# Will this change to a Trainium2 kernel pass its check?

The kernel runs 3 model parts in a row (granite350, mixerl, yuan) on the 8 cores of one Trainium2 chip. It is written with Tile and Bass and kept as a source tree under src/, which a build step joins into one file. The check builds it, runs it in the instruction-level simulator with the race detector on, and compares the outputs with a reference. The source before the change passes.

## The change

~~~diff
--- a/src/granite350/order.py
+++ b/src/granite350/order.py
@@ -29,7 +29,7 @@
     def first():
         mixer_fold.scale(S, nc, k)
         S.pool.wait(S.dve, S.dve.n)
-        blank(S, nc, k.y.y0, *k.y.y2)
+        blank(S, nc, k.y.y0)
     with k.beats.section("granite_early") as S:
         mlp.early(S, nc, k, (first, lambda: fold.scale(S, nc, k, 0)))
     ex.pair(g.got[mlp.rows(mlp.EARLY, True), :], g.part[mlp.rows(mlp.EARLY, False), :])
--- a/src/granite350/plan.py
+++ b/src/granite350/plan.py
@@ -30,8 +30,8 @@
         xs=[at(cell, f"xs{e}", [128, 8, 64]) for e, cell in enumerate(("xo", "part"))],
         xr=[ar.place(f"g_xr{e}", [128, 8, 64], BF, RECV + 28736 + 1024 * e) for e in range(2)],
         xT=[at("hT", "xT0", [128, 8, 128]), at("qT", "xT1", [128, 8, 128], at=2048)],
-        got=ar.place("g_got", [128, 1024], BF, RECV + 30784),
-        fr=ar.place("g_fr", [128, 1], F32, RECV + 32832),
+        got=ar.place("g_got", [128, 1024], BF, RECV),
+        fr=ar.place("g_fr", [128, 1], F32, RECV + 30784),
         fo=at("small2", "fo", [128, 1], F32, 448),
         sg=[at("p", f"sg{i}", [128, 512], F32, 2048 * i) for i in range(2)],
         hid=[at("mixN", f"hid{i}", [128, 512], at=1024 * i) for i in range(2)],
--- a/src/mixerl/channels.py
+++ b/src/mixerl/channels.py
@@ -3,7 +3,7 @@
 from src.common.types import ACT, BF, F32
 from src.mixerl import config as C
 from src.yuan import fold as yuan_fold
-NORM_BANKS = (4, 5, 0)
+NORM_BANKS = (4, 5, 4)
 def factors(S, nc, k):
     m, c = k.m, k.consts
     for j in range(C.TILES):
@@ -55,28 +55,26 @@
 def first(S, nc, k):
     m, c, ar = k.m, k.consts, k.arena
     k.hT_ready = {}
-    scaled = [yuan_fold.scale(S, nc, k, i) for i in (2, 3)]
+    scaled = yuan_fold.scale(S, nc, k, 3)
     factors(S, nc, k)
     norm(S, nc, k, C.FIRST)
+    S.dve.wait(S.act, scaled)
+    yuan_fold.add(S, nc, k, 3)
     up(S, nc, k, C.FIRST)
-    S.pe.wait(S.act, k.gelu_done[0])
-    norm(S, nc, k, C.LAST)
-    S.dve.wait(S.act, scaled[1])
-    for i in (2, 3):
-        yuan_fold.add(S, nc, k, i)
     for j in C.FIRST:
         down(S, nc, k, j)
     k.gelu_done = []
-    S.leave(S.pe, m.hT, c.ident, c.zeros, k.stream.tiles["m_up"], *ar.pairs[0:2], *m.hj)
+    S.leave(S.pe, m.hT, c.ident, c.zeros, k.stream.tiles["m_up"], *ar.pairs[0:2], *m.hj[0:2])
     S.leave(S.act, m.hT, m.gc, m.b_up, *ar.pairs[0:2])
-    S.leave(S.dve, m.x2full, m.hT, m.small, *ar.pairs[0:2], *m.hj)
+    S.leave(S.dve, m.x2full, m.hT, m.small, *ar.pairs[0:2], *m.hj[0:2])
     S.leave(S.pool, m.small, c.half)
 def last(S, nc, k):
-    m, ar = k.m, k.arena
-    k.hT_ready = {j: (S.act, 0) for j in C.LAST}
+    m, c, ar = k.m, k.consts, k.arena
+    norm(S, nc, k, C.LAST)
     up(S, nc, k, C.LAST)
     k.gelu_done = []
     nc.scalar.preload_act_table(ACT.Silu)
-    S.leave(S.pe, m.hT, m.gc, k.stream.tiles["m_up"], *ar.pairs[0:2])
+    S.leave(S.pe, m.hT, m.gc, c.ident, k.stream.tiles["m_up"], *ar.pairs[0:3], m.hj[2])
     S.leave(S.act, m.gc, m.b_up, *ar.pairs[0:2])
+    S.leave(S.dve, m.x2full, m.hT, m.small, m.hj[2], ar.pairs[2])
 
--- a/src/mixerl/order.py
+++ b/src/mixerl/order.py
@@ -24,6 +24,7 @@
     yuan_fold.section(k, 1, 2)
     with section("granite_late_down") as S:
         mlp.late_down(S, nc, k)
+    yuan_fold.section(k, 2, 3)
     ex.pair(g.got[mlp.rows(mlp.LATE, True), :], g.part[mlp.rows(mlp.LATE, False), :])
     warm.waiting(k, 6, 12)
     k.stream.batch("y_in6", sent=(m.x2b,))
@@ -32,15 +33,12 @@
     for j in C.FIRST:
         ex.scatter(m.got[j], m.part[j])
     k.stream.batch("y_in7", sent=m.part[0:2])
-    yuan_fold.section(k, 4, 6)
     with section("mixer_last") as S:
         channels.last(S, nc, k)
+    yuan_fold.section(k, 4, 5)
     warm.waiting(k, 7, 8)
-    with section("granite_late_output") as S:
-        mlp.output(S, nc, k, mlp.LATE)
-    for j in C.FIRST:
-        with section(f"mixer_output{j}") as S:
-            output.run(S, nc, k, j)
+    with section("mixer_output") as S:
+        output.first(S, nc, k)
     ex.gather_rows(m.y1[0], m.y1o[0])
     with section("yuan_pad") as S:
         yuan_hidden.pad_weights(S, nc, k)
@@ -48,6 +46,8 @@
     with section("mixer_down2") as S:
         channels.down(S, nc, k, 2)
     ex.scatter(m.got[2], m.part[2])
-    yuan_fold.section(k, 6, 8)
+    yuan_fold.section(k, 5, 8)
+    with section("granite_late_output") as S:
+        mlp.output(S, nc, k, mlp.LATE)
     warm.waiting(k, 7, 20)
 
--- a/src/mixerl/output.py
+++ b/src/mixerl/output.py
@@ -1,8 +1,18 @@
 from src.common import reduce
-def run(S, nc, k, j, bank=6):
+from src.common.types import ALU
+def first(S, nc, k, bank=6):
     m, c, ar = k.m, k.consts, k.arena
-    out = m.y1o[0][:, j, :] if j < 2 else m.y1o[1][:]
-    reduce.run(S, nc, c.ident, ar.bank(bank)[:, 0:128], [m.got[j][:, q, :] for q in range(8)], m.x2[:, j, :], out)
-    S.leave(S.pe, m.got[j], c.ident, ar.pairs[bank // 2])
-    S.leave(S.dve, m.x2, m.y1o[j // 2], ar.pairs[bank // 2])
+    out = ar.bank(bank)[:, 0:256]
+    for j in range(2):
+        for q in range(8):
+            last = nc.tensor.matmul(out[:, 128 * j : 128 * j + 128], lhsT=c.ident[:], rhs=m.got[j][:, q, :], start=j + q == 0, stop=j + q == 8)
+    S.dve.wait(S.pe, S.pe.mark(last))
+    S.dve.mark(nc.vector.tensor_tensor(m.y1o[0][:], out.rearrange("p (j f) -> p j f", j=2), m.x2[:, 0:2, :], op=ALU.add))
+    S.leave(S.pe, *m.got[0:2], c.ident, ar.pairs[bank // 2])
+    S.leave(S.dve, m.x2, m.y1o[0], ar.pairs[bank // 2])
+def last(S, nc, k, bank):
+    m, c, ar = k.m, k.consts, k.arena
+    reduce.run(S, nc, c.ident, ar.bank(bank)[:, 0:128], [m.got[2][:, q, :] for q in range(8)], m.x2[:, 2, :], m.y1o[1][:])
+    S.leave(S.pe, m.got[2], c.ident, ar.pairs[bank // 2])
+    S.leave(S.dve, m.x2, m.y1o[1], ar.pairs[bank // 2])
 
--- a/src/results.py
+++ b/src/results.py
@@ -1,7 +1,7 @@
 from src.yuan.config import UNITS
 def blank(S, nc, *tiles):
     for t in tiles:
-        S.pool.mark(nc.gpsimd.memset(t[:], 0.0))
+        S.pool.settle(nc.gpsimd.memset(t[:], 0.0))
         S.leave(S.pool, t)
 def store(k, outs):
     g, m, y, start = k.g, k.m, k.y, k.nc.sync.dma_start
--- a/src/yuan/hidden.py
+++ b/src/yuan/hidden.py
@@ -1,5 +1,6 @@
 from src.common.matmul import accumulate
 from src.common.types import ACT, ALU
+from src.results import blank
 from src.yuan import config as C
 from src.yuan import norm
 RING = (0, 1, 3)
@@ -17,6 +18,7 @@
         marks.append(accumulate(S, nc, out, [(w[i][:, q, a : a + n], m.yT[:, i, :]) for i in range(8)]))
     pad_units(S, nc, k)
     S.dve.wait(S.pool, S.pool.n)
+    blank(S, nc, *m.y2)
     for b, q in ((0, 0), (0, 1), (1, 0)):
         product(b, q)
     norm.factors(S, nc, k)
--- a/src/yuan/order.py
+++ b/src/yuan/order.py
@@ -7,7 +7,7 @@
         norm.turn(S, nc, k)
         hidden.run(S, nc, k)
         S.pe.wait(S.dve, k.hid_done[3])
-        mixer_output.run(S, nc, k, 2, bank=0)
+        mixer_output.last(S, nc, k, bank=0)
         for h in range(2):
             hidden.down(S, nc, k, 0, h, first=True)
     ex.gather(y.y0[:], k.g.y0[:])
~~~

## Review

The diff moves g_got to RECV and g_fr to RECV + 30784 in src/granite350/plan.py, drops y.y2 from the blanking in src/granite350/order.py, and reorders fold sections. This look, which follows the plan.py hunk, asks what else is placed at RECV offsets in that plan and what lies beside g_got.

~~~text
$ cat -n src/granite350/plan.py | sed -n '1,50p'
1	from types import SimpleNamespace
2	from src.common.arena import RECV
3	from src.common.types import BF, F32
4	ORDER = "(h p k) -> p h k"
5	def tensors(ar):
6	    def at(cell, name, shape, dtype=BF, at=0):
7	        return ar.cell(cell, "g_" + name, shape, dtype, at)
8	    return SimpleNamespace(
9	        x=at("x", "x", [128, 1024]),
10	        y0=at("y0", "y0", [128, 1024]),
11	        hT=at("hT", "hT", [128, 8, 128]),
12	        rope_a=at("rope_a", "rope_a", [128, 1024], F32),
13	        rope_b=at("rope_b", "rope_b", [128, 1024], F32),
14	        kr=at("kr", "kr", [128, 256]),
15	        v=at("v", "v", [128, 256]),
16	        qr=at("qr", "qr", [128, 1024]),
17	        vx=at("vx", "vx", [128, 8, 4, 65]),
18	        kT=at("kT", "kT", [128, 4, 8, 128]),
19	        kTp=ar.place("g_kTp", [128, 4, 6, 128], BF, RECV + 36928),
20	        qT=at("qT", "qT", [128, 4, 8, 4, 16]),
21	        p=[at("p", f"p{i}", [128, 512], at=1024 * i) for i in range(4)],
22	        mixT=at("mixT", "mixT", [128, 2, 4, 128]),
23	        mixN=at("mixN", "mixN", [128, 2, 4, 2, 64]),
24	        small=at("small", "small", [128, 64], F32),
25	        mrow=at("small", "mrow", [128, 16], at=256),
26	        junk0=at("mixT", "junk0", [128, 1024]),
27	        x1=at("rope_a", "x1", [128, 1024], F32),
28	        hidT=at("rope_b", "hidT", [128, 4, 4, 128]),
29	        x1b=at("qr", "x1b", [128, 1024]),
30	        xs=[at(cell, f"xs{e}", [128, 8, 64]) for e, cell in enumerate(("xo", "part"))],
31	        xr=[ar.place(f"g_xr{e}", [128, 8, 64], BF, RECV + 28736 + 1024 * e) for e in range(2)],
32	        xT=[at("hT", "xT0", [128, 8, 128]), at("qT", "xT1", [128, 8, 128], at=2048)],
33	        got=ar.place("g_got", [128, 1024], BF, RECV + 30784),
34	        fr=ar.place("g_fr", [128, 1], F32, RECV + 32832),
35	        fo=at("small2", "fo", [128, 1], F32, 448),
36	        sg=[at("p", f"sg{i}", [128, 512], F32, 2048 * i) for i in range(2)],
37	        hid=[at("mixN", f"hid{i}", [128, 512], at=1024 * i) for i in range(2)],
38	        junk=at("qT", "junk", [128, 1024]),
39	        part=at("xs", "part", [128, 1024]),
40	        kall=ar.place("g_kall", [128, 8, 256], BF, RECV),
41	        vall=ar.place("g_vall", [128, 8, 256], BF, RECV + 4096),
42	    )
43	def tile(x, t):
44	    return x.rearrange("p (h c k) -> p h k c", h=2, k=4)[:, t // 4, t % 4, :]
45	def loads(stream, w):
46	    def rows(name, h, cols=slice(0, 1024)):
47	        return w[name].rearrange("(h p k) n -> p h k n", h=2, k=4)[:, h, :, cols]
48	    def narrow(name):
49	        part = (w[name].rearrange("(h p k) n -> p h (k n)", h=2, k=4), lambda t: t[:].rearrange("p (h k) n -> p h (k n)", h=2))
50	        stream.add(name, [128, 8, 256], [part])
~~~

The lines show g_kall at RECV for 4096 bytes, g_vall at RECV + 4096, g_xr at RECV + 28736, and g_kTp at RECV + 36928. The moved g_got covers RECV to RECV + 2048, over g_kall. g_fr at RECV + 30784 follows g_xr. This look asks which places in src/ are built on RECV, to find other neighbours of both.

~~~text
$ grep -rnE 'RECV|ar\.place\(' src
src/common/arena.py:3:RING, CONST, RECV, WORK = 0, 106496, 110592, 163328
src/setup.py:2:from src.common.arena import CONST, RECV, Arena, Region
src/setup.py:20:    region = Region(ar, CONST, RECV)
src/granite350/plan.py:2:from src.common.arena import RECV
src/granite350/plan.py:19:        kTp=ar.place("g_kTp", [128, 4, 6, 128], BF, RECV + 36928),
src/granite350/plan.py:31:        xr=[ar.place(f"g_xr{e}", [128, 8, 64], BF, RECV + 28736 + 1024 * e) for e in range(2)],
src/granite350/plan.py:33:        got=ar.place("g_got", [128, 1024], BF, RECV + 30784),
src/granite350/plan.py:34:        fr=ar.place("g_fr", [128, 1], F32, RECV + 32832),
src/granite350/plan.py:40:        kall=ar.place("g_kall", [128, 8, 256], BF, RECV),
src/granite350/plan.py:41:        vall=ar.place("g_vall", [128, 8, 256], BF, RECV + 4096),
src/mixerl/plan.py:2:from src.common.arena import RECV
src/mixerl/plan.py:8:        return ar.place("m_" + name, shape, BF, RECV + at)
src/yuan/plan.py:2:from src.common.arena import RECV
src/yuan/plan.py:9:        return ar.place("y_" + name, shape, BF, RECV + at)
~~~

The list shows two more plans placed on RECV: src/mixerl/plan.py line 8 and src/yuan/plan.py line 9, where y2 from the diff may lie. This look, which follows line 9, asks where yuan's received tiles and y2 lie against g_got at RECV and g_fr at RECV + 30784.

~~~text
$ cat -n src/yuan/plan.py | sed -n '1,50p'
1	from types import SimpleNamespace
2	from src.common.arena import RECV
3	from src.common.types import BF, F32
4	from src.yuan import config as C
5	def tensors(ar):
6	    def at(cell, name, shape, dtype=BF, at=0):
7	        return ar.cell(cell, "y_" + name, shape, dtype, at)
8	    def recv(at, name, shape):
9	        return ar.place("y_" + name, shape, BF, RECV + at)
10	    return SimpleNamespace(
11	        yT=at("rope_b", "yT", [128, 8, 256]),
12	        rt=at("qr", "rt", [128, 2, 128], F32),
13	        rb=at("qr", "rb", [128, 256], F32, 1024),
14	        junk=[at("xs", "junk0", [128, 1024]), at("xo", "junk1", [128, 1024])],
15	        hid=at("vx", "hid", [128, 6, 256]),
16	        tg=[at("mixT", f"tg{i}", [128, 256], F32, 1024 * i) for i in range(2)],
17	        tu=[at("mixN", f"tu{i}", [128, 256], F32, 1024 * i) for i in range(2)],
18	        sg=[at("x", f"sg{i}", [128, 256], F32, 1024 * i) for i in range(2)],
19	        part=[at("kT", f"part{i}", [128, 1024], at=2048 * i) for i in range(4)],
20	        out=[at("vx", f"out{i}", [128, 128], at=3072 + 256 * i) for i in range(4)],
21	        small=at("small", "small", [128, 8], F32),
22	        got=[recv(28736 + 2048 * i, f"got{i}", [128, 8, 128]) for i in range(4)],
23	        y0=recv(36928, "y0all", [128, 7, 1024]),
24	        y2=[recv(2048 * i, f"y2all{i}", [128, 7, 128]) for i in range(4)],
25	    )
26	def loads_in(stream, w, blocks):
27	    for i in blocks:
28	        parts = []
29	        for half in range(2):
30	            for q, name in enumerate(("w_gate", "w_up")):
31	                row = C.HALF * half + 128 * i
32	                parts.append((w[name][row : row + 128, :], lambda t, n=2 * half + q: t[:, n, :]))
33	        stream.add(f"y_in{i}", [128, 4, C.OWN], parts)
34	def loads_down(stream, w):
35	    for i in range(3):
36	        parts = []
37	        for q in range(2):
38	            a, n = C.HID[2 * i + q]
39	            parts.append((w["w_down"][a : a + n, :], lambda t, q=q, n=n: t[0:n, q, :]))
40	        stream.add(f"y_down{i}", [128, 2, C.DIM], parts, slot=(11, 12, 10)[i])
~~~

y_y2all0 lies at RECV for 1792 bytes, inside the new g_got, and y_got1 at RECV + 30784 covers the new g_fr. Hazard one: blanking y2 over g_got before granite's late output has read it. src/mixerl/plan.py line 8 places tiles in RECV as well. This look asks where m_got and other mixer tiles lie, and where m_hj lies.

~~~text
$ cat -n src/mixerl/plan.py | sed -n '1,40p'
1	from types import SimpleNamespace
2	from src.common.arena import RECV
3	from src.common.types import BF, F32
4	def tensors(ar):
5	    def at(cell, name, shape, dtype=BF, at=0, wide=False):
6	        return ar.cell(cell, "m_" + name, shape, dtype, at, wide)
7	    def recv(at, name, shape):
8	        return ar.place("m_" + name, shape, BF, RECV + at)
9	    return SimpleNamespace(
10	        hn=at("x", "hn", [128, 1024]),
11	        hj=[at("kT", f"hj{i}", [128, 1024], at=2048 * i) for i in range(3)],
12	        hT=at("qT", "hT", [128, 8, 384], wide=True),
13	        gc=at("vx", "gc", [128, 4, 384]),
14	        x2b=at("vx", "x2b", [128, 420], at=3072),
15	        part=[at("rope_b", "part0", [128, 8, 128]), at("rope_b", "part1", [128, 8, 128], at=2048), at("hT", "part2", [128, 8, 128])],
16	        gt=at("mixT", "gt", [128, 4, 128]),
17	        h=at("mixT", "h", [128, 3, 128], at=1024),
18	        x2=at("part", "x2", [128, 3, 128], F32),
19	        y1o=[at("kr", "y1o0", [128, 2, 128]), at("v", "y1o1", [128, 128])],
20	        small=at("small2", "small", [128, 64], F32),
21	        b_up=at("small2", "b_up", [128, 4], F32, 256),
22	        xt=recv(8192, "xt", [128, 3, 128]),
23	        ht=recv(8960, "ht", [128, 3, 128]),
24	        x2full=recv(9728, "x2full", [128, 8, 420]),
25	        got=[recv(16448 + 2048 * j, f"got{j}", [128, 8, 128]) for j in range(3)],
26	        y1=[recv(22592, "y1a", [128, 8, 2, 128]), recv(26688, "y1b", [128, 8, 128])],
27	    )
28	def loads(stream, w, *names):
29	    tok = [
30	        (w["w_tu0"].rearrange("(k p) n -> p k n", p=128), lambda t: t[:, 0:1536].rearrange("p (k n) -> p k n", k=3)),
31	        (w["w_td0"].rearrange("(k p) n -> p k n", p=128), lambda t: t[:, 1536:3072].rearrange("p (k n) -> p k n", k=4)),
32	    ]
33	    every = {
34	        "m_tok": ([128, 3072], tok),
35	        "m_up": ([128, 8, 512], [(w["w_c0up"].rearrange("(p k) n -> p k n", p=128), lambda t: t[:])]),
36	        "m_down": ([128, 4, 1024], [(w["w_c0down"].rearrange("(k p) n -> p k n", p=128), lambda t: t[:])]),
37	    }
38	    for name in names:
39	        stream.add(name, *every[name])
~~~

Mixer receive tiles run from RECV + 8192 to y1b's end at RECV + 28736, so they miss both moved tiles; m_hj2 lies in cell kT at 4096, as y_part2 does. The diff hunk in src/granite350/order.py blanks y0 and later fills g_got. This look, from that hunk, asks when kall is last read, and when g_got and g_fr are filled.

~~~text
$ cat -n src/granite350/order.py | sed -n '1,50p'
1	from src.granite350 import attention, front, mixout, mlp, query
2	from src.mixerl import fold as mixer_fold
3	from src.results import blank
4	from src.yuan import fold
5	def run(k):
6	    nc, g, c, ex = k.nc, k.g, k.consts, k.ex
7	    gains = [(eng, c.gains[i], k.sems[n], list(c.gain_loads(2 * i, 2 * i + 2))) for i, (eng, n) in enumerate(((nc.scalar, "gains"), (nc.sync, "late")))]
8	    rows = (nc.sync, c.raw, k.sems["rows"], list(c.row_loads()))
9	    own = [(nc.sync, tile, k.sems[n], [(tile[:], src[:].unsqueeze(0).broadcast_to((128, 128)))]) for n, (tile, src) in k.rows.items()]
10	    rows_to_all = dict(repeat="R (j i) f -> S (i R) j f", sizes={"i": 16})
11	    k.pid_sp = nc.sync.partition_id()
12	    x, cos, sin = (front.own_rows(k, n, t) for n, t in (("x", g.x), ("cos", k.cos), ("sin", k.sin)))
13	    k.stream.batch(gains[0], x, "w_k", cos, sin, "w_v")
14	    with k.beats.section("granite_consts") as S:
15	        front.constants(S, nc, k)
16	    k.attn = query.State()
17	    with k.beats.section("granite_front") as S:
18	        front.run(S, nc, k)
19	        query.run(S, nc, k)
20	    for out, src in ((g.kall, g.kr), (g.vall, g.v)):
21	        ex.send(out[:], src[:], **rows_to_all)
22	    k.stream.batch("w_o1", gains[1], rows, *own, "w_down1", sent=(g.kr, g.v))
23	    with k.beats.section("granite_own") as S:
24	        attention.run(S, nc, k)
25	        mixout.run(S, nc, k)
26	    for out, src in ((g.xr[0], g.xs[0]), (g.xr[1], g.xs[1]), (g.fr, g.fo)):
27	        ex.pair(out[:], src[:])
28	    k.stream.batch("y_in3", sent=(*g.xs, g.fo))
29	    def first():
30	        mixer_fold.scale(S, nc, k)
31	        S.pool.wait(S.dve, S.dve.n)
32	        blank(S, nc, k.y.y0, *k.y.y2)
33	    with k.beats.section("granite_early") as S:
34	        mlp.early(S, nc, k, (first, lambda: fold.scale(S, nc, k, 0)))
35	    ex.pair(g.got[mlp.rows(mlp.EARLY, True), :], g.part[mlp.rows(mlp.EARLY, False), :])
36	    with k.beats.section("granite_late_gate") as S:
37	        mlp.late_gate(S, nc, k)
38	    fold.section(k, 0, 1, scaled=True)
~~~

The diff moves fold sections and granite_late_output in src/mixerl/order.py. This look, from that hunk, asks what stands between the late exchange into g.got, its late output, and the later yuan sections.

~~~text
$ cat -n src/mixerl/order.py | sed -n '1,60p'
1	from src.common import warm
2	from src.granite350 import mlp
3	from src.granite350.config import EARLY
4	from src.mixerl import channels, hand, output, tokens
5	from src.mixerl import config as C
6	from src.yuan import fold as yuan_fold
7	from src.yuan import hidden as yuan_hidden
8	def run(k):
9	    nc, g, m, ex, section = k.nc, k.g, k.m, k.ex, k.beats.section
10	    own = dict(rearrange="R (j i) (S f) -> S (i R) j f", sizes={"i": 16})
11	    with section("mixer_hand") as S:
12	        mlp.output(S, nc, k, mlp.EARLY)
13	        hand.run(S, nc, k)
14	    ex.send(m.ht[:], m.hn[0:EARLY, :], **own)
15	    ex.send(m.xt[:], g.y0[0:EARLY, :], **own)
16	    with section("granite_late_up") as S:
17	        mlp.late_up(S, nc, k)
18	        S.pool.mark(nc.gpsimd.tensor_copy(k.consts.ident32[:], k.consts.ident[:]))
19	        S.leave(S.pool, k.consts.ident, k.consts.ident32)
20	    k.stream.batch("m_down", sent=(m.hn, g.y0))
21	    with section("mixer_tokens") as S:
22	        tokens.run(S, nc, k)
23	    ex.gather_rows(m.x2full, m.x2b)
24	    yuan_fold.section(k, 1, 2)
25	    with section("granite_late_down") as S:
26	        mlp.late_down(S, nc, k)
27	    ex.pair(g.got[mlp.rows(mlp.LATE, True), :], g.part[mlp.rows(mlp.LATE, False), :])
28	    warm.waiting(k, 6, 12)
29	    k.stream.batch("y_in6", sent=(m.x2b,))
30	    with section("mixer_channels") as S:
31	        channels.first(S, nc, k)
32	    for j in C.FIRST:
33	        ex.scatter(m.got[j], m.part[j])
34	    k.stream.batch("y_in7", sent=m.part[0:2])
35	    yuan_fold.section(k, 4, 6)
36	    with section("mixer_last") as S:
37	        channels.last(S, nc, k)
38	    warm.waiting(k, 7, 8)
39	    with section("granite_late_output") as S:
40	        mlp.output(S, nc, k, mlp.LATE)
41	    for j in C.FIRST:
42	        with section(f"mixer_output{j}") as S:
43	            output.run(S, nc, k, j)
44	    ex.gather_rows(m.y1[0], m.y1o[0])
45	    with section("yuan_pad") as S:
46	        yuan_hidden.pad_weights(S, nc, k)
47	    k.stream.batch("y_down2", sent=m.y1o[0:1])
48	    with section("mixer_down2") as S:
49	        channels.down(S, nc, k, 2)
50	    ex.scatter(m.got[2], m.part[2])
51	    yuan_fold.section(k, 6, 8)
52	    warm.waiting(k, 7, 20)
~~~

Early g.got is filled at granite order line 35 after the xr exchange at line 27; late g.got is filled at mixer order line 27, and its output section moves after fold 5 to 8. Hazard two: g_got landing on an unread g_kall. Hazard three: y2 is blanked later. src/results.py, from the diff, is opened to ask how blank and store use y2.

~~~text
$ cat -n src/results.py | sed -n '1,50p'
1	from src.yuan.config import UNITS
2	def blank(S, nc, *tiles):
3	    for t in tiles:
4	        S.pool.mark(nc.gpsimd.memset(t[:], 0.0))
5	        S.leave(S.pool, t)
6	def store(k, outs):
7	    g, m, y, start = k.g, k.m, k.y, k.nc.sync.dma_start
8	    for j in range(2):
9	        start(out=_rows(outs[1], j), in_=m.y1[0][:, :, j, :])
10	    for c in range(8):
11	        rows = outs[0].rearrange("(p c) d -> c p d", c=8)[c]
12	        start(out=rows, in_=y.y0[:, c - 1, :] if c else g.y0[:])
13	    start(out=_rows(outs[1], 2), in_=m.y1[1][:])
14	    for i, (t, h) in enumerate(UNITS):
15	        dst = outs[2][128 * t : 128 * t + 128, 1024 * h : 1024 * h + 1024]
16	        start(out=dst[:, 0:128], in_=y.out[i][:])
17	        start(out=dst[:, 128:1024], in_=y.y2[i][:].rearrange("p c f -> p (c f)"))
18	def _rows(out, j):
19	    return out[128 * j : 128 * j + 128, :].rearrange("p (c f) -> p c f", c=8)
~~~

Line 17 of src/results.py stores y2 beside y.out, so y2 likely receives other cores' columns; blanking it later could erase or race with such arrivals. src/yuan/order.py is in the diff. This look asks where y2 is sent or filled, and what stands between hidden.run and that.

~~~text
$ cat -n src/yuan/order.py | sed -n '1,45p'
1	from src.mixerl import output as mixer_output
2	from src.yuan import config as C
3	from src.yuan import hidden, norm, output
4	def run(k):
5	    nc, m, y, ex, section = k.nc, k.m, k.y, k.ex, k.beats.section
6	    with section("yuan_hidden") as S:
7	        norm.turn(S, nc, k)
8	        hidden.run(S, nc, k)
9	        S.pe.wait(S.dve, k.hid_done[3])
10	        mixer_output.run(S, nc, k, 2, bank=0)
11	        for h in range(2):
12	            hidden.down(S, nc, k, 0, h, first=True)
13	    ex.gather(y.y0[:], k.g.y0[:])
14	    for i, (t, h) in enumerate(C.UNITS):
15	        if t:
16	            with section(f"yuan_down{h}") as S:
17	                hidden.down(S, nc, k, t, h)
18	        ex.scatter(y.got[i], y.part[i])
19	        if i == 1:
20	            ex.gather_rows(m.y1[1], m.y1o[1])
21	    for i in range(len(C.UNITS)):
22	        with section(f"yuan_output{i}") as S:
23	            output.run(S, nc, k, i)
24	        ex.gather(y.y2[i][:], y.out[i][:])
~~~

src/mixerl/order.py lines 14 to 50 show calls of ex.send, ex.gather_rows, ex.pair and ex.scatter, and src/yuan/order.py adds ex.gather. This look, from those names, asks where these are defined.

~~~text
$ grep -rnE 'def (pair|send|scatter|gather|gather_rows|settle|leave|wait|mark|section|scale|add)\b|ex\.[a-z_]+\(' src
src/common/section.py:4:    def mark(self, inst):
src/common/section.py:8:    def settle(self, inst):
src/common/section.py:11:    def wait(self, line, n):
src/common/section.py:29:    def leave(self, line, *tensors):
src/common/section.py:36:    def section(self, name):
src/common/stream.py:9:    def add(self, name, shape, parts, slot=None):
src/common/exchange.py:8:    def send(self, out, src, **pattern):
src/common/exchange.py:12:    def gather_rows(self, out, src):
src/common/exchange.py:16:    def scatter(self, out, src):
src/common/exchange.py:18:    def pair(self, out, src):
src/common/exchange.py:25:    def gather(self, out, src):
src/granite350/order.py:21:        ex.send(out[:], src[:], **rows_to_all)
src/granite350/order.py:27:        ex.pair(out[:], src[:])
src/granite350/order.py:35:    ex.pair(g.got[mlp.rows(mlp.EARLY, True), :], g.part[mlp.rows(mlp.EARLY, False), :])
src/mixerl/order.py:14:    ex.send(m.ht[:], m.hn[0:EARLY, :], **own)
src/mixerl/order.py:15:    ex.send(m.xt[:], g.y0[0:EARLY, :], **own)
src/mixerl/order.py:23:    ex.gather_rows(m.x2full, m.x2b)
src/mixerl/order.py:27:    ex.pair(g.got[mlp.rows(mlp.LATE, True), :], g.part[mlp.rows(mlp.LATE, False), :])
src/mixerl/order.py:33:        ex.scatter(m.got[j], m.part[j])
src/mixerl/order.py:44:    ex.gather_rows(m.y1[0], m.y1o[0])
src/mixerl/order.py:50:    ex.scatter(m.got[2], m.part[2])
src/mixerl/fold.py:15:def scale(S, nc, k):
src/yuan/order.py:13:    ex.gather(y.y0[:], k.g.y0[:])
src/yuan/order.py:18:        ex.scatter(y.got[i], y.part[i])
src/yuan/order.py:20:            ex.gather_rows(m.y1[1], m.y1o[1])
src/yuan/order.py:24:        ex.gather(y.y2[i][:], y.out[i][:])
src/yuan/fold.py:9:def scale(S, nc, k, i):
src/yuan/fold.py:14:def add(S, nc, k, i):
src/yuan/fold.py:18:def section(k, a, b, scaled=False):
~~~

The order lines show y2 filled by ex.gather at line 24 after the y.got scatters at line 18, while the blanking would now sit in yuan_hidden, section line 6. Mark, settle, wait and leave are defined in src/common/section.py. This look asks what each orders, to decide hazards one and three.

~~~text
$ cat -n src/common/section.py | sed -n '1,60p'
1	class Line:
2	    def __init__(self, eng, sem):
3	        self.eng, self.sem, self.n, self.met = eng, sem, 0, {}
4	    def mark(self, inst):
5	        inst.then_inc(self.sem, 1)
6	        self.n += 1
7	        return self.n
8	    def settle(self, inst):
9	        self.wait(self, self.mark(inst))
10	        return self.n
11	    def wait(self, line, n):
12	        if n > self.met.get(line, 0):
13	            self.eng.wait_ge(line.sem, n)
14	            self.met[line] = n
15	class Section:
16	    def __init__(self, tc, sems, name):
17	        self.tc, self.name, self.done = tc, name, {}
18	        nc = tc.nc
19	        self.pe, self.act, self.dve, self.pool = (Line(e, s) for e, s in zip((nc.tensor, nc.scalar, nc.vector, nc.gpsimd), sems))
20	    def __enter__(self):
21	        self.body = self.tc.tile_critical(name=self.name, done=self.done)
22	        self.body.__enter__()
23	        return self
24	    def __exit__(self, *exc):
25	        for line in (self.pe, self.act, self.dve, self.pool):
26	            if line.n:
27	                self.done.setdefault((line.sem, line.n), [])
28	        return self.body.__exit__(*exc)
29	    def leave(self, line, *tensors):
30	        if line.n:
31	            self.done.setdefault((line.sem, line.n), []).extend(t[:] for t in tensors)
32	class Beats:
33	    def __init__(self, tc):
34	        self.tc, self.k = tc, 0
35	        self.sets = [[tc.alloc_semaphore(f"{e}{i}") for e in ("pe", "act", "dve", "pool")] for i in range(2)]
36	    def section(self, name):
37	        self.k += 1
38	        return Section(self.tc, self.sets[self.k % 2], name)
~~~

section.py shows that settle makes the marking engine wait for its own instruction, while leave lists tiles by semaphore count, and wait can make one engine wait for another engine's count. Blank's order with remote writers is not shown there. src/common/exchange.py holds pair, scatter and gather. This look asks which engine or queue issues them and what each tells receivers.

~~~text
$ cat -n src/common/exchange.py | sed -n '1,60p'
1	from concourse import mybir
2	from concourse.replica_groups import get_cc_xor_peer_info
3	from src.common.types import ALL, I32
4	class Exchange:
5	    def __init__(self, tc, stack, buffers, count):
6	        self.tc, self.k = tc, 0
7	        self.cc = stack.enter_context(tc.collective(replica_groups=ALL, shared_outs=[b[:] for b in buffers], sems=count))
8	    def send(self, out, src, **pattern):
9	        sem = self._next()
10	        inc = self.cc.remote_dma_broadcast_einops(out, src, remote_sem=sem, **pattern)
11	        self.cc.wait_inc(sem, inc, acquire=[out])
12	    def gather_rows(self, out, src):
13	        src = src[:].bitcast(I32)
14	        out, src = (_flat(t, n) for t, n in ((out[:].bitcast(I32), 2), (src, 1)))
15	        self.send(out, src, repeat="R p f -> S p R f")
16	    def scatter(self, out, src):
17	        self.send(out[:], _flat(src[:], 1), rearrange="R p (S f) -> S p R f")
18	    def pair(self, out, src):
19	        sem = self._next()
20	        out, src = (_flat(t, 1) for t in (out, src))
21	        for arm in self.tc.SwitchCoreId([mybir.EngineType.Pool], n=128):
22	            peer = get_cc_xor_peer_info(arm.logical % 128, 1)
23	            self.cc.remote_dma(out.bitcast(I32), src.bitcast(I32), remote_sem=sem, pid=peer.peer_pid, routing_id=peer.peer_routing_id, dma_engine_mask=peer.peer_dma_mask)
24	        self.cc.wait_inc(sem, bin(peer.peer_dma_mask).count("1"), acquire=[out])
25	    def gather(self, out, src):
26	        sem = self._next()
27	        for arm in self.tc.SwitchCoreId([mybir.EngineType.Pool], n=128):
28	            core = arm.logical % 128
29	            rank = core % 8
30	            if rank:
31	                peer = get_cc_xor_peer_info(core, rank)
32	                self.cc.remote_dma(out[:, rank - 1, :], src, remote_sem=sem, pid=peer.peer_pid, routing_id=peer.peer_routing_id, dma_engine_mask=peer.peer_dma_mask)
33	            else:
34	                masks = [get_cc_xor_peer_info(core + r, r).peer_dma_mask for r in range(1, 8)]
35	                self.cc.wait_inc(sem, sum(bin(m).count("1") for m in masks), acquire=[out])
36	    def _next(self):
37	        self.k += 1
38	        return self.cc.sems[self.k - 1]
39	def _flat(ap, dims):
40	    names = "abcd"[: len(ap.shape) - 1]
41	    kept, merged = names[: dims - 1], names[dims - 1 :]
42	    return ap.rearrange(f"p {' '.join(names)} -> p {' '.join(kept)} ({' '.join(merged)})") if len(merged) > 1 else ap
~~~

exchange.py lines 21 to 35 show pair and gather sent under SwitchCoreId on Pool, so settled memsets precede later y.got scatters if those are also Pool's, which is likely. Hazard four: output.first starts bank 6 once for two column ranges. This look asks which lines of src/ read or leave g.got and which matmuls set start, from diff names.

~~~text
$ grep -rnE 'start=|g\.got|y\.y2|m\.y2|\.kall' src
src/common/warm.py:3:        nc.tensor.matmul(k.arena.bank(bank)[:, 0:256], lhsT=k.consts.ident[:], rhs=k.consts.zeros[:], start=True, stop=True)
src/common/warm.py:7:    S.pe.mark(nc.tensor.matmul(k.arena.bank(bank)[:, 0:128], lhsT=c.ident[:], rhs=c.ident[:], start=True, stop=True))
src/common/reduce.py:5:        last = nc.tensor.matmul(bank, lhsT=ident[:], rhs=part, start=i == 0, stop=i == n - 1)
src/common/matmul.py:4:        inst = nc.tensor.matmul(out, lhsT=lhsT, rhs=rhs, start=first and i == 0, stop=last and i == n - 1)
src/results.py:17:        start(out=dst[:, 128:1024], in_=y.y2[i][:].rearrange("p c f -> p (c f)"))
src/setup.py:43:    buffers = [g.kall, g.vall, *g.xr, g.fr, g.got, m.xt, m.ht, m.x2full, *m.got, *m.y1, *y.got, y.y0, *y.y2]
src/granite350/probs.py:27:        last = nc.tensor.matmul(bank[:, at : at + 128], lhsT=m.kT[:, kv, b, :], rhs=queries[:, 0:128], start=True, stop=True)
src/granite350/probs.py:29:            last = nc.tensor.matmul(bank[:, at + 128 : at + 128 * n], lhsT=m.kTp[:, kv, b, :], rhs=queries[:, 128:], start=True, stop=True)
src/granite350/probs.py:46:            last = nc.tensor.matmul(out[:, t, :], lhsT=m.p[q % 4][:, a : a + 128], rhs=m.vx[:, b, kv, :], start=first, stop=end)
src/granite350/order.py:20:    for out, src in ((g.kall, g.kr), (g.vall, g.v)):
src/granite350/order.py:32:        blank(S, nc, k.y.y0, *k.y.y2)
src/granite350/order.py:35:    ex.pair(g.got[mlp.rows(mlp.EARLY, True), :], g.part[mlp.rows(mlp.EARLY, False), :])
src/granite350/mixout.py:19:            last = nc.tensor.matmul(ar.bank(4 + n), lhsT=m.mixT[:, kp, g, :], rhs=wo[:, g, 512 * n : 512 * n + 512], start=kp + g == 0, stop=kp == 1 and g == 3)
src/granite350/attention.py:27:    S.leave(S.pe, m.hT, k.stream.tiles["w_q1"], m.kall, m.kT, m.kTp, m.qT, m.mrow, m.vx, m.qr, m.mixN, c.ident, c.zeros, *m.p)
src/granite350/scores.py:14:        nc.tensor.matmul(pair[:, a:b], lhsT=lhsT, rhs=keys[:, a:b], start=True, stop=True)
src/granite350/scores.py:16:    S.dve.wait(S.pe, S.pe.mark(nc.tensor.matmul(pair[:, n - 256 : n], lhsT=lhsT, rhs=own, start=True, stop=True)))
src/granite350/scores.py:26:        last = nc.tensor.matmul(out[:, 128 * t : 128 * t + 128], lhsT=m.mrow[:, u : u + 1], rhs=c.ident[:], start=True, stop=True)
src/granite350/keys.py:6:    srcs = [m.kall[:, b, 128 * kp : 128 * kp + 128] for b in range(8)]
src/mixerl/tokens.py:14:            last = nc.tensor.matmul(out, lhsT=up[:, i, 128 * n : 128 * n + 128], rhs=m.h[:, i, :], start=i == 0, stop=i == 2)
src/mixerl/tokens.py:20:            last = nc.tensor.matmul(places[j], lhsT=down[:, i, 128 * j : 128 * j + 128], rhs=m.gt[:, i, :], start=i == 0 and j < 2, stop=i == 3 and j != 1)
src/mixerl/order.py:27:    ex.pair(g.got[mlp.rows(mlp.LATE, True), :], g.part[mlp.rows(mlp.LATE, False), :])
src/mixerl/fold.py:8:            last = nc.tensor.matmul(out[:, n : n + 1], lhsT=w[:, i, 128 * n : 128 * n + 128], rhs=k.b_c16[:, i : i + 1], start=i == 0, stop=i == 7)
src/yuan/order.py:24:        ex.gather(y.y2[i][:], y.out[i][:])
src/yuan/hidden.py:53:            inst = nc.tensor.matmul(bank, lhsT=m.hid[:, b, 128 * t : 128 * t + 128], rhs=w[:, b % 2, 512 * q : 512 * q + 512], start=b == 0, stop=b == last)
~~~

The grep shows g.kall left by attention.py line 27 and read at keys.py line 6, and tokens.py line 20 never setting start for j of 2 or more; it did not show the readers of g.got in the late output.

## Verdict

1. The change moves g_got to RECV (2048 bytes, over g_kall and y_y2all0), moves g_fr under y_got1, blanks y2 in yuan_hidden, and delays granite_late_output past the fold of 5 to 8.
2. g_got on g_kall: granite order.py line 24 runs attention, in a section that closes before the xs pair at line 27; the early pair at line 35 follows the partner's early MLP, which likely consumes xr. So attention's reads of g_kall likely precede the partner's write. mlp.py was not read.
3. y2 blanking: formerly in granite_early. Yuan order.py line 18 scatters y.got before line 24 gathers y2. exchange.py lines 21 and 27 put pair and gather on Pool; scatter is likely there too. With settle (section.py lines 8-10) Pool finishes the memsets first, so a remote y2 write, which likely needs that scatter's data, comes later.
4. Memset over g_got's late rows: granite_late_output precedes yuan_hidden in order; Tile's release of overlapping bytes is likely the guard, but the readers' leave lines were not seen. Open, weighed as small.
5. g_fr under y_got1: its exchange is line 27, long before the y scatters; its reader was not read. Likely closed.
6. One start for two ranges in bank 6: tokens.py line 20 sets start only for j below 2, which suggests a bank-wide start; not confirmed in docs.
7. NORM_BANKS, hT and hj2 moves: bodies of norm and down unread, open. The y2 memset weighs most and likely holds: passes.

Forecast: passes.

## The check

~~~text
tile_stack_granite350_mixerl_yuan.py: 42 modules, 1433 lines
Relative error of output 0 in the simulator: 1.542e-03
Relative error of output 1 in the simulator: 3.785e-03
Relative error of output 2 in the simulator: 4.892e-03
1 passed
~~~

## What the pass rests on

The kernel passed, without showing which order held. Late output now follows the m.got2 scatter, so the old place of g_got at RECV + 30784, inside y_got1, could meet remote writes. src/granite350/mlp.py defines output, called in the mixer order. This look asks which engine reads g.got there and what the section leaves behind.

~~~text
$ cat -n src/granite350/mlp.py | sed -n '75,130p'
75	    marks = products(S, nc, k, EARLY, "w_gate", ready)
76	    S.act.wait(S.dve, k.factors_ready)
77	    gated = gate(S, nc, k, EARLY, marks)
78	    fills[1]()
79	    hid = up(S, nc, k, EARLY, products(S, nc, k, EARLY, "w_up"), gated)
80	    ready = [flip(S, nc, k, EARLY, n, hid[n], line, copy) for n, (line, copy) in enumerate(((S.act, nc.scalar.copy), (S.dve, nc.vector.tensor_copy)))]
81	    for n in range(2):
82	        evacuate(S, nc, k, EARLY, n, down(S, nc, k, EARLY, n, ready))
83	    S.leave(S.pe, m.hidT, *m.hid, k.consts.ident, *[k.stream.tiles[f"w_down{h}"] for h in range(2)], *ar.pairs)
84	    S.leave(S.dve, m.xT[0], m.xr[0], m.x1, m.hidT, *m.hid, *m.sg, m.small, *ar.pairs)
85	    S.leave(S.act, m.part, m.hidT, m.small, *ar.pairs)
86	def late_gate(S, nc, k):
87	    gate(S, nc, k, LATE, products(S, nc, k, LATE, "w_gate"))
88	def late_up(S, nc, k):
89	    m, ar = k.g, k.arena
90	    hid = up(S, nc, k, LATE, products(S, nc, k, LATE, "w_up"), (0, 0))
91	    for n in range(2):
92	        flip(S, nc, k, LATE, n, hid[n], S.act, nc.scalar.copy)
93	    S.leave(S.pe, *m.hid, k.consts.ident, ar.pairs[2])
94	    S.leave(S.dve, *m.hid, *m.sg, m.small, ar.pairs[1])
95	    S.leave(S.act, m.hidT, ar.pairs[2])
96	def late_down(S, nc, k):
97	    m, ar = k.g, k.arena
98	    for n in range(2):
99	        evacuate(S, nc, k, LATE, n, down(S, nc, k, LATE, n))
100	    S.leave(S.pe, m.hidT, *[k.stream.tiles[f"w_down{h}"] for h in range(2)], ar.pairs[3])
101	    S.leave(S.act, m.part, ar.pairs[3])
102	    S.leave(S.dve, m.x1, ar.pairs[3])
103	def output(S, nc, k, e):
104	    m, own = k.g, rows(e, True)
105	    k.y0_ready = []
106	    for n, (line, eng) in enumerate(((S.dve, nc.vector), (S.pool, nc.gpsimd))):
107	        half = slice(512 * n, 512 * n + 512)
108	        k.y0_ready.append((line, line.settle(eng.tensor_tensor(m.y0[own, half], m.got[own, half], m.x1[own, half], op=ALU.add))))
109	        S.leave(line, m.y0, m.got, m.x1)
~~~

The changed src/mixerl/order.py is the file that places the late output against the m.got2 scatter. This look asks, in the tree as changed, exactly what lies between that scatter, the late output and the end of the mixer order.

~~~text
$ cat -n src/mixerl/order.py | sed -n '24,54p'
24	    yuan_fold.section(k, 1, 2)
25	    with section("granite_late_down") as S:
26	        mlp.late_down(S, nc, k)
27	    yuan_fold.section(k, 2, 3)
28	    ex.pair(g.got[mlp.rows(mlp.LATE, True), :], g.part[mlp.rows(mlp.LATE, False), :])
29	    warm.waiting(k, 6, 12)
30	    k.stream.batch("y_in6", sent=(m.x2b,))
31	    with section("mixer_channels") as S:
32	        channels.first(S, nc, k)
33	    for j in C.FIRST:
34	        ex.scatter(m.got[j], m.part[j])
35	    k.stream.batch("y_in7", sent=m.part[0:2])
36	    with section("mixer_last") as S:
37	        channels.last(S, nc, k)
38	    yuan_fold.section(k, 4, 5)
39	    warm.waiting(k, 7, 8)
40	    with section("mixer_output") as S:
41	        output.first(S, nc, k)
42	    ex.gather_rows(m.y1[0], m.y1o[0])
43	    with section("yuan_pad") as S:
44	        yuan_hidden.pad_weights(S, nc, k)
45	    k.stream.batch("y_down2", sent=m.y1o[0:1])
46	    with section("mixer_down2") as S:
47	        channels.down(S, nc, k, 2)
48	    ex.scatter(m.got[2], m.part[2])
49	    yuan_fold.section(k, 5, 8)
50	    with section("granite_late_output") as S:
51	        mlp.output(S, nc, k, mlp.LATE)
52	    warm.waiting(k, 7, 20)
~~~

Lines 106 to 109 of mlp.py show DVE reads columns 0 to 511 and Pool 512 to 1023 of g.got. Mixer lines 48 to 51 place this after the m.got2 scatter. An early wait for other arrivals could still order it. This look asks where wait_inc and acquire are described in tile.py.

~~~text
$ grep -rnE 'def wait_inc|acquire|def remote_dma' lib/concourse/tile.py
(library or docs, not printed)
~~~

The grep pointed to wait_inc at lines 727 to 801 of lib/concourse/tile.py, with its docstring naming what waits on arrivals. This look, from exchange.py lines 11 and 24, asks which other instructions wait for arrivals, since such waits could make a peer's y.got1 scatter follow this core's late output.

~~~text
$ cat -n lib/concourse/tile.py | sed -n '727,802p'
(library or docs, not printed)
~~~

The docstring did not show any wait by a peer on this core's late output: on one of the block's own semaphores (not a kept one) and without block_collective, wait_inc executes nothing itself; accesses to the buffers in acquire= that come later on this core hold until the data has arrived, as do some other instructions that the docstring lists. So the place of g_got likely carries the safety. Does the late read of g.got race with a peer's y.got1 scatter when both share bytes again?

The offset of g_got at RECV keeps it apart from y_got1 at RECV + 30784. The m.got2 scatter at line 48 of src/mixerl/order.py precedes granite_late_output at line 50, so a peer can finish mixer_output.last and scatter y.got1 with nothing that waits for this core's read of g.got at line 108 of mlp.py. With the old offsets, DVE's and Pool's late reads share bytes with that remote write, and the race detector should report a data race.

~~~diff
--- a/src/granite350/plan.py
+++ b/src/granite350/plan.py
@@ -30,8 +30,8 @@
         xs=[at(cell, f"xs{e}", [128, 8, 64]) for e, cell in enumerate(("xo", "part"))],
         xr=[ar.place(f"g_xr{e}", [128, 8, 64], BF, RECV + 28736 + 1024 * e) for e in range(2)],
         xT=[at("hT", "xT0", [128, 8, 128]), at("qT", "xT1", [128, 8, 128], at=2048)],
-        got=ar.place("g_got", [128, 1024], BF, RECV),
-        fr=ar.place("g_fr", [128, 1], F32, RECV + 30784),
+        got=ar.place("g_got", [128, 1024], BF, RECV + 30784),
+        fr=ar.place("g_fr", [128, 1], F32, RECV + 32832),
         fo=at("small2", "fo", [128, 1], F32, 448),
         sg=[at("p", f"sg{i}", [128, 512], F32, 2048 * i) for i in range(2)],
         hid=[at("mixN", f"hid{i}", [128, 512], at=1024 * i) for i in range(2)],
~~~

The build likely succeeds, and the run likely ends with a RaceCondition between the late output's read of g_got and a remote write of y_got1.

~~~text
tile_stack_granite350_mixerl_yuan.py: 42 modules, 1433 lines
E   concourse.bass_interp.WorkerRaceCondition: Worker process crashed during simulation: 1 (exit code 1), 3 (exit code 1), 4 (exit code 1), 5 (exit code 1), 6 (exit code 1), 7 (exit code 1), 8 (exit code 1)
E   Worker 1 raised bass_rust.RaceCondition: Multi-core race on timed_kernel/y_got1_182: prior op issued by core 0, current op issued by core 4 (detected on core 0)
E   WRITE(timed_kernel/y_got1_182) without proper synchronization with prior op READ(timed_kernel/g_got_124) which is core 0 Pool instruction #32, but this WRITE is only synchronized with core 0 Pool instructions through #31.
E   Prior Instruction I-2366 :  PL TensorTensor wait:S[collective_9_88]>=16 out=[dt.bfloat16@timed_kernel/g_y0_95_set+66048:[[1024, 64], [1, 512]]] in=[dt.bfloat16@timed_kernel/g_got_124_set+66048:[[1024, 64], [1, 512]], dt.float32@timed_kernel/g_x1_115_set+66048:[[1024, 64], [1, 512]]] op=AluOpType.add  update:S[pool0]++1 layer=timed_kernel
E   Current Instruction I-2795 :  PL RemoteDMABroadcastHostgenTriggerAnt wait:S[collective_13_88]>=16 out=[dt.bfloat16@timed_kernel/y_got1_182_set:[[1024, 128], [1, 1024]]] in=[dt.bfloat16@timed_kernel/y_part1_173_set:[[1024, 128], [1, 1024]]] contiguous_bytes=256 remote_sem=150 remote_sem_name=collective_16_88 local_sem_update=SyncUpdate(sync_type='semaphore', id=161, ant_name='DMAHOSTGEN1_88', update_mode='sem-add-imm', update_value=16, update_reg=None) src_stride_d=256 src_stride_i=262144 src_stride_j=0 dst_stride_s=256 dst_stride_i=262144 dst_stride_j=0 dim_i=128 dim_j=1 dst_shared=False cce=0 cce_dtype=0 replica_group_size=8 port_peer_only=False  layer=timed_kernel
E   Prior READ AP: PhysicalAccessPattern(ap=[[1024, 64], [1, 512]], offset=66048, dtype=dt.bfloat16, dynamic_ap_info=None, memref='timed_kernel/g_got_124', memsetref='timed_kernel/g_got_124_set', shape_register=None, bass_ap=None)
E   Current WRITE AP: PhysicalAccessPattern(ap=[[1024, 128], [1, 128]], offset=512, dtype=dt.bfloat16, dynamic_ap_info=None, memref='timed_kernel/y_got1_182', memsetref='timed_kernel/y_got1_182_set', shape_register=None, bass_ap=None)
E   Shadow view of prior READ:1069
E   Shadow view of current WRITE:1281
E   Prior Instruction Traceback:
E     File "test_sim_stack_granite350_mixerl_yuan.py", line 1161, in test_tile_stack_granite350_mixerl_yuan
E       _rtest()
E     File "test_sim_stack_granite350_mixerl_yuan.py", line 867, in test_tile_stack_granite350_mixerl_yuan
E       _ret = tile_stack_granite350_mixerl_yuan_kernel(tc, ins, outs)
E     File "src/main.py:11, in tile_stack_granite350_mixerl_yuan_kernel
E       schedule__run(tc, ins, outs)
E     File "src/schedule.py:10, in schedule__run
E       mixerl_order__run(k)
E     File "src/mixerl/order.py:51, in mixerl_order__run
E       granite350_mlp__output(S, nc, k, granite350_mlp__LATE)
E     File "src/granite350/mlp.py:108, in granite350_mlp__output
E       k.y0_ready.append((line, line.settle(eng.tensor_tensor(m.y0[own, half], m.got[own, half], m.x1[own, half], op=common_types__ALU.add))))
E   Current Instruction Traceback:
E     File "test_sim_stack_granite350_mixerl_yuan.py", line 1161, in test_tile_stack_granite350_mixerl_yuan
E       _rtest()
E     File "test_sim_stack_granite350_mixerl_yuan.py", line 867, in test_tile_stack_granite350_mixerl_yuan
E       _ret = tile_stack_granite350_mixerl_yuan_kernel(tc, ins, outs)
E     File "src/main.py:11, in tile_stack_granite350_mixerl_yuan_kernel
E       schedule__run(tc, ins, outs)
E     File "src/schedule.py:11, in schedule__run
E       yuan_order__run(k)
E     File "src/yuan/order.py:18, in yuan_order__run
E       ex.scatter(y.got[i], y.part[i])
E     File "src/common/exchange.py:17, in scatter
E       self.send(out[:], common_exchange___flat(src[:], 1), rearrange="R p (S f) -> S p R f")
E     File "src/common/exchange.py:10, in send
E       inc = self.cc.remote_dma_broadcast_einops(out, src, remote_sem=sem, **pattern)
E     File "concourse/tile.py", line 989, in remote_dma_broadcast_einops
E     File "concourse/bass.py", line 830, in remote_dma_broadcast_einops
E   (The other workers' errors are in this exception's `raised`, and on stderr.)
1 failed
~~~

## Why

In src/granite350/plan.py the change places g_got at RECV, clear of y_got1 at RECV + 30784; src/mixerl/order.py now has granite_late_output (line 50) after the m.got[2] scatter (line 48). With g_got and g_fr back at their old offsets, the run failed with a RaceCondition: core 4's write of y_got1, which waited on collective_13 (the m.got[2] scatter's semaphore, counting back from collective_16), was synchronized with core 0's Pool instructions only through #31, while Pool's late read of g_got was #32. The runs do not isolate the late output's move from the other moves, nor what orders y2's later blanking or g_got's arrival over g_kall.

To carry away: g_got sharing bytes with y_got1 held with the late output before the m.got[2] scatter and failed with it after; with it after, g_got at RECV held.

Read before the verdict: src/granite350/plan.py:1-50, src/yuan/plan.py:1-50, src/mixerl/plan.py:1-40, src/granite350/order.py:1-50, src/mixerl/order.py:1-60, src/results.py:1-50, src/yuan/order.py:1-45, src/common/section.py:1-60, src/common/exchange.py:1-60.
